# Will this change to a Trainium2 kernel pass its check?

The kernel runs 3 model parts in a row (pythia, gemma, granited) on the 8 cores of one Trainium2 chip. It is written with Tile and Bass and kept as a source tree under src/, which a build step joins into one file. The check builds it, runs it in the instruction-level simulator with the race detector on, and compares the outputs with a reference. The source before the change passes.

## The change

~~~diff
--- a/src/common/arena.py
+++ b/src/common/arena.py
@@ -1,8 +1,8 @@
-from src.common.env import F32
+from src.common.env import BF16, F32
 BANK = 2048
 KB = 1024
-CONSTS = {"common": (0, 3 * KB), "pythia": (3 * KB, 11 * KB), "gemma": (11 * KB, 28 * KB), "granited": (3 * KB, 11 * KB)}
-ACT0 = 28 * KB
+CONSTS = {"common": (0, 3 * KB), "pythia": (3 * KB, 12 * KB), "gemma": (12 * KB, 29 * KB), "granited": (3 * KB, 12 * KB)}
+ACT0 = 29 * KB
 X = ACT0
 NT = X + 26 * KB
 HA = NT + 20 * KB
@@ -25,7 +25,7 @@
         assert self.top[layer] <= CONSTS[layer][1], (name, self.top[layer])
         return self.sb(f"{layer}_{name}", shape, dtype, at)
 def bytes_of(shape, dtype):
-    size = 4 if dtype == F32 else 2
+    size = 2 if dtype == BF16 else 4
     for n in shape[1:]:
         size *= n
     return (size + 31) // 32 * 32
--- a/src/common/consts.py
+++ b/src/common/consts.py
@@ -1,4 +1,5 @@
-from src.common.env import ALU, BF16, F32, P
+from src.common import arena
+from src.common.env import ALU, BF16, F32, I32, P
 NEG = -1e30
 class Consts:
     def __init__(self, env):
@@ -13,17 +14,20 @@
         nc.gpsimd.memset(self.thirds[:], 0.0)
         nc.gpsimd.affine_select(out=self.thirds[:], in_=self.thirds[:], compare_op=ALU.not_equal, fill=1.0, base=0, pattern=[[0, 32], [-1, 3]], channel_multiplier=1)
         self.place = a.const("common", "place", [P, 8, P], BF16)
-        nc.gpsimd.memset(self.place[:], 0.0)
+        nc.vector.memset(self.place[:], 0.0)
+        gap = a.const("common", "gap", [P, 16], I32)
+        nc.gpsimd.iota(gap[:], pattern=[[-1, 16]], base=16, channel_multiplier=1)
+        nc.vector.tensor_single_scalar(out=gap[:], in_=gap[:], scalar=15, op=ALU.bitwise_and)
+        same = a.const("common", "same_p", [P, 16], BF16)
+        nc.vector.tensor_single_scalar(out=same[:], in_=gap[:], scalar=0.0, op=ALU.is_equal)
         for j in range(8):
-            for r in range(8):
-                step, first = (6, j) if j < 6 else (2, 90 + j)
-                cols = self.place[:, j, first : first + 16 * step - step + 1 : step]
-                nc.gpsimd.affine_select(out=cols, in_=cols, compare_op=ALU.not_equal, fill=1.0, base=-16 * r, pattern=[[-1, 16]], channel_multiplier=1)
-def to_owner_rows(env, vectors, raw_at):
+            step, first = (6, j) if j < 6 else (2, 90 + j)
+            nc.vector.tensor_copy(out=self.place[:, j, first : first + 16 * step - step + 1 : step], in_=same[:])
+def to_owner_rows(env, vectors, slot):
     nc, a = env.nc, env.arena
     raws = []
     for j, v in enumerate(vectors):
-        raw = a.sb(f"third_raw{j}", [3, 768], BF16, raw_at + 1536 * j)
+        raw = a.sb(f"third_raw{j}", [3, 768], BF16, arena.RECV + 1536 * (slot + j))
         nc.gpsimd.dma_start(out=raw[:], in_=v.rearrange("(q f) -> q f", q=3))
         raws.append(raw)
     out = []
--- a/src/common/env.py
+++ b/src/common/env.py
@@ -2,6 +2,7 @@
 from concourse import mybir
 BF16 = mybir.dt.bfloat16
 F32 = mybir.dt.float32
+I32 = mybir.dt.int32
 ALU = mybir.AluOpType
 ACT = mybir.ActivationFunctionType
 AXX = mybir.AxisListType.X
--- a/src/common/norm.py
+++ b/src/common/norm.py
@@ -1,6 +1,4 @@
-from concourse import mybir
-from src.common.env import ACT, ALU, P
-I32 = mybir.dt.int32
+from src.common.env import ACT, ALU, I32
 MAGIC = 1597463007.0
 STEPS = 3
 def rstd(env, out, mean_sq, eps, scratch):
--- a/src/common/stream.py
+++ b/src/common/stream.py
@@ -4,6 +4,8 @@
     def __init__(self, env, base=arena.RING, end=arena.RING_END):
         self.env, self.base, self.end = env, base, end
         self.at, self.count = base, 0
+    def rewind(self):
+        self.at = self.base
     def take(self, name, shape):
         size = 2
         for n in shape[1:]:
--- a/src/gemma/tables.py
+++ b/src/gemma/tables.py
@@ -1,12 +1,13 @@
+from src.common.arena import RECV
 from src.common.consts import NEG, to_owner_rows
 from src.common.env import ALU, BF16, F32, P
 from src.gemma import config as c
 def load(env):
     nc, a, i = env.nc, env.arena, env.ins
     st = env.state["gm"] = {}
-    for name in ("g_a", "g_a2", "g_m", "g_m2"):
+    for slot, name in enumerate(("g_a", "g_a2", "g_m", "g_m2")):
         st[name] = a.const("gemma", name, [c.ROWS, c.F], F32)
-        for h, ps in enumerate(to_owner_rows(env, [i[f"gemma_{name}"]], c.HA)):
+        for h, ps in enumerate(to_owner_rows(env, [i[f"gemma_{name}"]], 2 + slot)):
             nc.vector.tensor_single_scalar(out=st[name][:, 384 * h : 384 * h + 384], in_=ps[:], scalar=1.0, op=ALU.add)
     same = st["same"] = a.const("gemma", "same", [c.ROWS, 32, c.Q], F32)
     nc.gpsimd.memset(same[:], 1.0 / c.D)
@@ -18,7 +19,7 @@
     nc.gpsimd.affine_select(out=mask[:, 2], in_=mask[:, 2], compare_op=ALU.is_ge, fill=NEG, base=0, pattern=[[-1, P]], channel_multiplier=1)
     st["rot"] = []
     for name in ("gemma_cos", "gemma_sin"):
-        raw = a.sb("rot_raw", [P, 4, P], BF16, c.HA + 2048)
+        raw = a.sb("rot_raw", [P, 4, P], BF16, RECV + 9216)
         nc.gpsimd.dma_start(out=raw[:], in_=i[name].rearrange("(i p) c -> p i c", p=P))
         ps = env.state["tp"].next("rot_t", [P, 4, P], BF16)
         for j in range(4):
--- a/src/pythia/mlp.py
+++ b/src/pythia/mlp.py
@@ -19,24 +19,26 @@
         nc.scalar.activation(out=hid[:, m, :], in_=acc[:], func=ACT.Gelu_apprx_tanh, bias=st["py"]["b_up"][:, m : m + 1])
 def load_out(env):
     w_o, w_d, n = env.ins["pythia_w_o"], env.ins["pythia_w_down"], c.OUT_CHUNK
-    o = env.stream.load("py_o", [P, 3, c.D], lambda t: [(t[:, 0:2, :], w_o[0:256, :].rearrange("(k p) n -> p k n", p=P)), (t[0:64, 2, :], w_o[256:320, :])])
     def pieces(s):
         return lambda t: [(t[:], w_d[:, s * n : (s + 1) * n].rearrange("(k p) n -> p k n", p=P))]
-    return o, [env.stream.load("py_down", [P, c.FF // P, n], pieces(s)) for s in range(c.D // n)]
+    env.stream.rewind()
+    down = [env.stream.load("py_down", [P, c.FF // P, n], pieces(s)) for s in range(c.D // n)]
+    o = env.stream.load("py_o", [P, 3, c.D], lambda t: [(t[:, 0:2, :], w_o[0:256, :].rearrange("(k p) n -> p k n", p=P)), (t[0:64, 2, :], w_o[256:320, :])])
+    return o, down
 def out(env, half, weights):
     nc, st = env.nc, env.state
     w_o, w_d = weights
     part = env.arena.sb(f"part{half}", [P, 2, c.D], BF16, c.PART_AT[half])
     n, kf = c.OUT_CHUNK, c.FF // P
-    for a in range(2):
-        toks = slice(P * (2 * half + a), P * (2 * half + a) + P)
-        for s in range(c.D // n):
+    for s in range(c.D // n):
+        for a in range(2):
+            toks = slice(P * (2 * half + a), P * (2 * half + a) + P)
             acc = st["acc"].next("out_acc", [P, n])
             for k in range(kf):
                 nc.tensor.matmul(acc[:], lhsT=st["py_hid"][:, k, toks], rhs=w_d[s][:, k, :], start=k == 0, stop=False)
             for k, rows in enumerate((P, P, 64)):
                 nc.tensor.matmul(acc[:], lhsT=st["py_mixt"][0:rows, k, toks], rhs=w_o[0:rows, k, s * n : (s + 1) * n], start=False, stop=k == 2)
-            copy = nc.scalar.copy if s % 2 else nc.vector.tensor_copy
+            copy = nc.scalar.copy if a else nc.vector.tensor_copy
             copy(out=part[:, a, s * n : (s + 1) * n], in_=acc[:])
     return part
 
--- a/src/pythia/owner.py
+++ b/src/pythia/owner.py
@@ -9,9 +9,9 @@
     bias = env.arena.const("pythia", "ob", [P, F], F32)
     nc.gpsimd.memset(bias[96:128, :], 0.0)
     both = [i["pythia_b_o"], i["pythia_b_down"]]
-    for h, ps in enumerate(to_owner_rows(env, [v[0 : Q * F] for v in both], c.HA)):
+    for h, ps in enumerate(to_owner_rows(env, [v[0 : Q * F] for v in both], 0)):
         nc.vector.tensor_copy(out=bias[0:96, 384 * h : 384 * h + 384], in_=ps[:])
-    tail = env.arena.sb("tail_raw", [P, 2, TAIL], BF16, c.HA + 4096)
+    tail = env.arena.const("pythia", "tail_raw", [P, 2, TAIL], BF16)
     for j, v in enumerate(both):
         nc.gpsimd.dma_start(out=tail[96:128, j], in_=v[Q * F :].partition_broadcast(32))
     nc.gpsimd.tensor_tensor(out=bias[96:128, 0:TAIL], in0=tail[96:128, 0], in1=tail[96:128, 1], op=ALU.add)
--- a/src/schedule.py
+++ b/src/schedule.py
@@ -35,24 +35,25 @@
 def pythia(env):
     w_qkv = py_qkv.load_weights(env)
     py_front.run(env)
-    for half in range(2):
-        py_qkv.run(env, half, w_qkv)
+    py_qkv.run(env, 0, w_qkv)
+    py_owner.load_bias(env)
+    gm_tables.load(env)
+    py_qkv.run(env, 1, w_qkv)
     for i in range(4):
         py_attention.run(env, i)
     py_mlp.up(env, py_mlp.load_up(env))
-    py_owner.load_bias(env)
-    gm_tables.load(env)
     w_out = py_mlp.load_out(env)
     env.state["gm_h"] = []
+    xo = [py_owner.load_x(env, half) for half in range(2)]
     for half in range(2):
-        xo = py_owner.load_x(env, half)
         part = py_mlp.out(env, half, w_out)
-        yb = py_owner.run(env, half, part, xo)
+        yb = py_owner.run(env, half, part, xo[half])
         env.state["gm_h"].append(gm_owner.enter(env, half, yb))
         py_owner.publish(env, half, yb)
 def gemma(env):
     w_qkv = gm_qkv.load_weights(env)
     w_o = gm_mlp.load_o(env)
+    gr_tables.load(env)
     h2 = []
     for half in range(2):
         gm_qkv.run(env, half, env.state["gm_h"][half], w_qkv)
@@ -60,7 +61,6 @@
             gm_attention.run(env, i)
         part = gm_mlp.attention_out(env, half, w_o)
         h2.append(gm_owner.middle(env, half, part))
-    gr_tables.load(env)
     gm_mlp.gate_up(env, h2, gm_mlp.load_gate_up(env))
     w_down = gm_mlp.load_down(env)
     for half in range(2):
~~~

## Review

The diff moves memory addresses, load order and constants. This opens the arena file: where do RECV, HA, RING and the constant regions lie, and which regions overlap?

~~~text
$ cat -n src/common/arena.py | sed -n '1,60p'
1	from src.common.env import F32
2	BANK = 2048
3	KB = 1024
4	CONSTS = {"common": (0, 3 * KB), "pythia": (3 * KB, 11 * KB), "gemma": (11 * KB, 28 * KB), "granited": (3 * KB, 11 * KB)}
5	ACT0 = 28 * KB
6	X = ACT0
7	NT = X + 26 * KB
8	HA = NT + 20 * KB
9	G = HA + 20 * KB
10	RECV = G + 18 * KB
11	RING = RECV + 10 * KB
12	RING_END = 191 * KB
13	class Arena:
14	    def __init__(self, tc, stack):
15	        self.sbuf = stack.enter_context(tc.sbuf_pool(name="arena", bufs=1))
16	        self.psum = stack.enter_context(tc.psum_pool(name="banks", bufs=1))
17	        self.top = {layer: start for layer, (start, _) in CONSTS.items()}
18	    def sb(self, name, shape, dtype, at):
19	        return self.sbuf.tile(list(shape), dtype, name=name, tag=f"{name}@{at}", offset=at)
20	    def bank(self, name, bank, shape, dtype=F32):
21	        return self.psum.tile(list(shape), dtype, name=name, tag=f"{name}@{bank}", offset=bank * BANK)
22	    def const(self, layer, name, shape, dtype):
23	        at = self.top[layer]
24	        self.top[layer] = at + bytes_of(shape, dtype)
25	        assert self.top[layer] <= CONSTS[layer][1], (name, self.top[layer])
26	        return self.sb(f"{layer}_{name}", shape, dtype, at)
27	def bytes_of(shape, dtype):
28	    size = 4 if dtype == F32 else 2
29	    for n in shape[1:]:
30	        size *= n
31	    return (size + 31) // 32 * 32
32	class Banks:
33	    def __init__(self, arena, banks):
34	        self.arena, self.banks, self.turn = arena, banks, 0
35	    def next(self, name, shape, dtype=F32):
36	        bank = self.banks[self.turn % len(self.banks)]
37	        self.turn += 1
38	        return self.arena.bank(name, bank, shape, dtype)
~~~

The arena places tiles by fixed offsets: HA at 74 KB, RECV at 112 KB, RING at 122 KB before the change. The diff adds a rewind to the weight stream. This opens the stream: how does it take addresses, wrap, and choose a queue?

~~~text
$ cat -n src/common/stream.py | sed -n '1,50p'
1	from src.common import arena
2	from src.common.env import BF16
3	class Stream:
4	    def __init__(self, env, base=arena.RING, end=arena.RING_END):
5	        self.env, self.base, self.end = env, base, end
6	        self.at, self.count = base, 0
7	    def take(self, name, shape):
8	        size = 2
9	        for n in shape[1:]:
10	            size *= n
11	        size = (size + 31) // 32 * 32
12	        if self.at + size > self.end:
13	            self.at = self.base
14	        at, self.at = self.at, self.at + size
15	        self.count += 1
16	        return self.env.arena.sb(f"{name}_w{self.count}", shape, BF16, at)
17	    def load(self, name, shape, pieces):
18	        t = self.take(name, shape)
19	        for part, src in pieces(t):
20	            self.env.nc.sync.dma_start(out=part, in_=src)
21	        return t
~~~

Stream loads are issued on sync. The diff rewrites the placement matrix. This opens the constants: how is place built, and which PSUM pool does to_owner_rows draw on?

~~~text
$ cat -n src/common/consts.py | sed -n '1,50p'
1	from src.common.env import ALU, BF16, F32, P
2	NEG = -1e30
3	class Consts:
4	    def __init__(self, env):
5	        nc, a = env.nc, env.arena
6	        self.ident = a.const("common", "ident", [P, P], BF16)
7	        nc.gpsimd.memset(self.ident[:], 0.0)
8	        nc.gpsimd.affine_select(out=self.ident[:], in_=self.ident[:], compare_op=ALU.not_equal, fill=1.0, base=0, pattern=[[-1, P]], channel_multiplier=1)
9	        self.causal = a.const("common", "causal", [P, P], BF16)
10	        nc.gpsimd.memset(self.causal[:], 0.0)
11	        nc.gpsimd.affine_select(out=self.causal[:], in_=self.causal[:], compare_op=ALU.is_ge, fill=NEG, base=0, pattern=[[-1, P]], channel_multiplier=1)
12	        self.thirds = a.const("common", "thirds", [3, 32, 3], BF16)
13	        nc.gpsimd.memset(self.thirds[:], 0.0)
14	        nc.gpsimd.affine_select(out=self.thirds[:], in_=self.thirds[:], compare_op=ALU.not_equal, fill=1.0, base=0, pattern=[[0, 32], [-1, 3]], channel_multiplier=1)
15	        self.place = a.const("common", "place", [P, 8, P], BF16)
16	        nc.gpsimd.memset(self.place[:], 0.0)
17	        for j in range(8):
18	            for r in range(8):
19	                step, first = (6, j) if j < 6 else (2, 90 + j)
20	                cols = self.place[:, j, first : first + 16 * step - step + 1 : step]
21	                nc.gpsimd.affine_select(out=cols, in_=cols, compare_op=ALU.not_equal, fill=1.0, base=-16 * r, pattern=[[-1, 16]], channel_multiplier=1)
22	def to_owner_rows(env, vectors, raw_at):
23	    nc, a = env.nc, env.arena
24	    raws = []
25	    for j, v in enumerate(vectors):
26	        raw = a.sb(f"third_raw{j}", [3, 768], BF16, raw_at + 1536 * j)
27	        nc.gpsimd.dma_start(out=raw[:], in_=v.rearrange("(q f) -> q f", q=3))
28	        raws.append(raw)
29	    out = []
30	    for h in range(2):
31	        ps = env.state["tp"].next("third", [96, 384])
32	        for j, raw in enumerate(raws):
33	            nc.tensor.matmul(ps[:], lhsT=env.consts.thirds[:].rearrange("q t r -> q (t r)"), rhs=raw[:, 384 * h : 384 * h + 384], start=j == 0, stop=j == len(raws) - 1)
34	        out.append(ps)
35	    return out
36	def rows_to_columns(env, layer, sources):
37	    nc, a = env.nc, env.arena
38	    counts = [s.shape[0] // P for s in sources]
39	    total = sum(counts)
40	    rows = a.const(layer, "rows", [total, P], BF16)
41	    at = 0
42	    for s, n in zip(sources, counts):
43	        nc.scalar.dma_start(out=rows[at : at + n, :], in_=s.rearrange("(k p) -> k p", p=P))
44	        at += n
45	    ps = a.bank(f"{layer}_t", 4, [P, total], BF16)
46	    nc.tensor.transpose(ps[:], rows[:], env.consts.ident[:total, :total])
47	    cols = a.const(layer, "cols", [P, total], F32)
48	    nc.vector.tensor_copy(out=cols[:], in_=ps[:])
49	    return cols
~~~

place fits common. The schedule moves load_bias between the two halves of qkv and load_x ahead of the two out halves. This opens the owner file: which tiles and addresses do load_bias, load_x, run and publish use?

~~~text
$ cat -n src/pythia/owner.py | sed -n '1,70p'
1	from concourse import bass
2	from src.common import exchange, owner
3	from src.common.consts import to_owner_rows
4	from src.common.env import ALU, BF16, CORES, F32, P
5	from src.pythia import config as c
6	Q, F, TAIL = 3, 768, 256
7	def load_bias(env):
8	    nc, i = env.nc, env.ins
9	    bias = env.arena.const("pythia", "ob", [P, F], F32)
10	    nc.gpsimd.memset(bias[96:128, :], 0.0)
11	    both = [i["pythia_b_o"], i["pythia_b_down"]]
12	    for h, ps in enumerate(to_owner_rows(env, [v[0 : Q * F] for v in both], c.HA)):
13	        nc.vector.tensor_copy(out=bias[0:96, 384 * h : 384 * h + 384], in_=ps[:])
14	    tail = env.arena.sb("tail_raw", [P, 2, TAIL], BF16, c.HA + 4096)
15	    for j, v in enumerate(both):
16	        nc.gpsimd.dma_start(out=tail[96:128, j], in_=v[Q * F :].partition_broadcast(32))
17	    nc.gpsimd.tensor_tensor(out=bias[96:128, 0:TAIL], in0=tail[96:128, 0], in1=tail[96:128, 1], op=ALU.add)
18	    env.state["py"]["out_bias"] = bias
19	def load_x(env, half):
20	    nc = env.nc
21	    xo = env.arena.sb(f"xo{half}", [P, F], BF16, c.OWN_AT[half])
22	    nc.gpsimd.memset(xo[96:128, :], 0.0)
23	    src = env.ins["pythia_x"].rearrange("(i a r p) c -> i a r p c", i=2, a=2, r=CORES)
24	    for a in range(2):
25	        rows = src[half, a, bass.ds(env.pid, 1)].rearrange("o p c -> (o p) c")
26	        for q in range(Q):
27	            nc.gpsimd.dma_start(out=xo[a * Q + q : 96 : 2 * Q, :], in_=rows[:, q * F : q * F + F])
28	        nc.gpsimd.dma_start(out=xo[96 + a : 128 : 2, 0:TAIL], in_=rows[:, Q * F :])
29	    return xo
30	def run(env, half, part, xo):
31	    nc, at = env.nc, c.OWN_AT[half]
32	    x = env.arena.sb(f"xof{half}", [P, F], F32, at + 3072)
33	    nc.gpsimd.tensor_tensor(out=x[:], in0=xo[:], in1=env.state["py"]["out_bias"][:], op=ALU.add)
34	    yb = env.arena.sb(f"y0b{half}", [P, F], BF16, at + 6144)
35	    nc.gpsimd.memset(yb[96:128, :], 0.0)
36	    recv = exchange.to_owners(env, part, half)
37	    for h, ps in enumerate(owner.sum_rows(env, recv, TAIL)):
38	        rows, cols = (P, slice(0, TAIL)) if h == 0 else (96, slice(384, 768))
39	        nc.vector.tensor_tensor(out=yb[0:rows, cols], in0=ps[0:rows, 0 : cols.stop - cols.start], in1=x[0:rows, cols], op=ALU.add)
40	        if h == 0:
41	            nc.vector.tensor_tensor(out=yb[0:96, TAIL:384], in0=ps[0:96, TAIL:], in1=x[0:96, TAIL:384], op=ALU.add)
42	    return yb
43	def publish(env, half, yb):
44	    nc = env.nc
45	    every = nc.dram_tensor(f"y0_all{half}", [CORES, P, F], BF16)
46	    exchange.gather(env, every[:, :, :], yb[:], "R p f -> S R p f", "out")
47	    out = env.outs[0].rearrange("(i a r p) c -> i a r p c", i=2, a=2, r=CORES)
48	    for a in range(2):
49	        main = every[:, 0:96, :].rearrange("r (p a q) f -> a r p q f", a=2, q=Q)
50	        tail = every[:, 96:128, 0:TAIL].rearrange("r (p a) f -> a r p f", a=2)
51	        nc.sync.dma_start(out=out[half, a, :, :, 0 : Q * F].rearrange("r p (q f) -> r p q f", q=Q), in_=main[a])
52	        nc.sync.dma_start(out=out[half, a, :, :, Q * F :], in_=tail[a])
~~~

Points to weigh: RECV scratch against collectives, ring rewind, the xo loads at X, tail_raw size. What are the pythia sizes?

~~~text
$ cat -n src/pythia/config.py | sed -n '1,40p'
1	from src.common.arena import G, HA, NT, X
2	T, D, HEADS, HD, FF = 512, 2560, 4, 80, 1280
3	ROT = 20
4	EPS = 1e-5
5	SCALE = 0.111803399
6	KT = D // 128
7	QKV = 3 * HEADS * HD
8	HALVES = 2
9	OUT_CHUNK = 512
10	QKV_AT = G
11	QKT_AT = G + 7680
12	P_AT = [X, X + 1024]
13	PT_AT = [X + 2048, X + 3072]
14	MIXN_AT = [X + 4096, X + 4736]
15	HID_AT = HA
16	MIXT_AT = HA + 10240
17	PART_AT = [NT, NT + 10240]
18	ROT_AT = [X + 5376, X + 6656]
19	OWN_AT = [X, X + 13 * 1024]
20	SHARD = {
21	    "pythia_w_q": (None, ("core_a", "core_b", "hbm")),
22	    "pythia_b_q": (("core_a", "core_b", "hbm"),),
23	    "pythia_w_k": (None, ("core_a", "core_b", "hbm")),
24	    "pythia_b_k": (("core_a", "core_b", "hbm"),),
25	    "pythia_w_v": (None, ("core_a", "core_b", "hbm")),
26	    "pythia_b_v": (("core_a", "core_b", "hbm"),),
27	    "pythia_w_o": (("core_a", "core_b", "hbm"), None),
28	    "pythia_w_up": (None, ("core_a", "core_b", "hbm")),
29	    "pythia_b_up": (("core_a", "core_b", "hbm"),),
30	    "pythia_w_down": (("core_a", "core_b", "hbm"), None),
31	}
~~~

The diff moves the scratch of the gemma tables to RECV. This opens the file: what are the shapes of its constants, which scratch do they use, and which engine writes each?

~~~text
$ cat -n src/gemma/tables.py | sed -n '1,35p'
1	from src.common.consts import NEG, to_owner_rows
2	from src.common.env import ALU, BF16, F32, P
3	from src.gemma import config as c
4	def load(env):
5	    nc, a, i = env.nc, env.arena, env.ins
6	    st = env.state["gm"] = {}
7	    for name in ("g_a", "g_a2", "g_m", "g_m2"):
8	        st[name] = a.const("gemma", name, [c.ROWS, c.F], F32)
9	        for h, ps in enumerate(to_owner_rows(env, [i[f"gemma_{name}"]], c.HA)):
10	            nc.vector.tensor_single_scalar(out=st[name][:, 384 * h : 384 * h + 384], in_=ps[:], scalar=1.0, op=ALU.add)
11	    same = st["same"] = a.const("gemma", "same", [c.ROWS, 32, c.Q], F32)
12	    nc.gpsimd.memset(same[:], 1.0 / c.D)
13	    nc.gpsimd.affine_select(out=same[:], in_=same[:], compare_op=ALU.is_ge, fill=0.0, base=0, pattern=[[-c.Q, 32], [0, c.Q]], channel_multiplier=1)
14	    nc.gpsimd.affine_select(out=same[:], in_=same[:], compare_op=ALU.is_ge, fill=0.0, base=c.Q - 1, pattern=[[c.Q, 32], [0, c.Q]], channel_multiplier=-1)
15	    mask = st["mask"] = a.const("gemma", "mask", [P, 3, P], F32)
16	    nc.gpsimd.memset(mask[:], 0.0)
17	    nc.gpsimd.affine_select(out=mask[:, 0], in_=mask[:, 0], compare_op=ALU.is_gt, fill=NEG, base=0, pattern=[[1, P]], channel_multiplier=-1)
18	    nc.gpsimd.affine_select(out=mask[:, 2], in_=mask[:, 2], compare_op=ALU.is_ge, fill=NEG, base=0, pattern=[[-1, P]], channel_multiplier=1)
19	    st["rot"] = []
20	    for name in ("gemma_cos", "gemma_sin"):
21	        raw = a.sb("rot_raw", [P, 4, P], BF16, c.HA + 2048)
22	        nc.gpsimd.dma_start(out=raw[:], in_=i[name].rearrange("(i p) c -> p i c", p=P))
23	        ps = env.state["tp"].next("rot_t", [P, 4, P], BF16)
24	        for j in range(4):
25	            nc.tensor.transpose(ps[:, j, :], raw[:, j, :], env.consts.ident[:])
26	        t = a.const("gemma", name, [P, c.T], BF16)
27	        nc.vector.tensor_copy(out=t[:], in_=ps[:].rearrange("p i t -> p (i t)"))
28	        st["rot"].append(t)
29	    st["small"] = a.const("gemma", "small", [P, 4, 5], F32)
~~~

The owner run calls exchange.to_owners and owner.sum_rows. This opens the exchange: where does the receive tile lie, and how are the collectives issued?

~~~text
$ cat -n src/common/exchange.py | sed -n '1,50p'
1	from src.common import arena
2	from src.common.env import BF16, GROUPS, P
3	def gather(env, out, src, pattern, stream=None, **sizes):
4	    with env.tc.collective(replica_groups=GROUPS, shared_outs=[out], sems=1, stream=stream) as cc:
5	        (recv,) = cc.sems
6	        inc = cc.remote_dma_broadcast_einops(out, src, remote_sem=recv, repeat=pattern, sizes=sizes)
7	        cc.wait_inc(recv, inc, acquire=[out])
8	def scatter(env, out, src, pattern, stream=None, **sizes):
9	    with env.tc.collective(replica_groups=GROUPS, shared_outs=[out], sems=1, stream=stream) as cc:
10	        (recv,) = cc.sems
11	        inc = cc.remote_dma_broadcast_einops(out, src, remote_sem=recv, rearrange=pattern, sizes=sizes)
12	        cc.wait_inc(recv, inc, acquire=[out])
13	def to_owners(env, part, stream):
14	    recv = env.arena.sb("recv", list(part.shape), BF16, arena.RECV)
15	    scatter(env, recv[:], part[:], "R (S p) a c -> S (R p) a c", stream)
16	    return recv
~~~

RECV holds one exchange tile and the old scratch lay at HA, under hid. How do docs/ describe what happens when a tile is placed at an offset where another tile still lives?

~~~text
$ grep -rnE 'offset=|overlap|releas' docs
(library or docs, not printed)
~~~

The exchange lines showed a scatter into recv at RECV with a stream argument. Where does the Tile library decide releases, overlaps and order between tiles of a pool?

~~~text
$ grep -rnE 'offset|overlap|def .*release|deadlock|priority' lib/concourse/tile.py
(library or docs, not printed)
~~~

The file docs/trainium-docs/programming-models/02-tile.md has a section on tile offsets. What does Tile wait for when offset tiles overlap?

~~~text
$ cat -n docs/trainium-docs/programming-models/02-tile.md | sed -n '25,100p'
(library or docs, not printed)
~~~

The earlier grep in lib/concourse/tile.py pointed to line 2354, on the barrier step that carries the shared access patterns. How does the barrier release the shared bytes, and how is it ordered against earlier tiles there, as third_raw now is under recv?

~~~text
$ cat -n lib/concourse/tile.py | sed -n '2340,2419p'
(library or docs, not printed)
~~~

In lib/concourse/tile.py, the docstring lines 2353 to 2355 say that, except on HBM pairs, the first barrier step alone carries the shared buffers and has high priority; on HBM pairs both steps have it and the second carries them. Its order against third_raw was not shown in code, and the iota restrictions were not shown either, so both are weighed as open. How does the changed kernel come out?

## Verdict

1. The change moves load_bias and the gemma tables between the qkv halves, with scratch at RECV instead of HA except tail_raw, now a pythia constant. It moves the granited tables ahead of the gemma halves, loads both xo tiles before the two out halves, rewinds the ring and rebuilds place.
2. RECV: six rows of 1536 bytes end at 9216, and rot_raw adds 1024, giving 10240, the 10 KB before RING. By Tile's page, a tile placed by offset gets its first write after the last use of whatever tiles were written there before it. Whether the high-priority entry signal keeps that order for recv was not read in code; likely it does.
3. Ring: after the rewind, five down slabs of 10240 and o of 15360 end at 66560, under 69632. They are traced after up, so their loads wait for the older slabs.
4. X: xo0 overlaps p, written earlier, and waits. xo1 starts at 13312.
5. Constants: common holds 256 + 256 + 192 + 2048 + 64 + 32 = 2848 of 3072 bytes. Pythia gains 1024 for tail_raw and 1024 of room. The granited tables are traced after the last read of out_bias.
6. place: (p - t + 16) & 15 is zero exactly where p equals 16r + t, as before. The iota rules remain open.
7. The heaviest risk is a wait cycle at RECV; the writes follow one another there and no last use seen needs a later tile at RECV, so the kernel likely passes.

Forecast: passes.

## The check

~~~text
tile_stack_pythia_gemma_granited.py: 27 modules, 1091 lines
Relative error of output 0 in the simulator: 3.958e-03
Relative error of output 1 in the simulator: 6.305e-03
Relative error of output 2 in the simulator: 7.582e-03
1 passed
~~~

## What the pass rests on

The check passed with relative errors of 3.958e-03, 6.305e-03 and 7.582e-03. It did not show why. The two xo loads are now traced together after the attention loop, and xo0 shares the first 1536 bytes of X with p. What happens if they are traced before it?

The place of the xo loads after the attention loop guards the bytes at X. xo0 lies on bytes 0 to 1535 from X and the p tiles on 0 to 1023 or 1024 to 2047, so xo0's first write waits for their last use. Traced before attention, xo0 takes the bytes first and keeps them until py_owner.run of half 0. The first write of p should then wait for that read. That read makes xof0, the sum of xo0 and out_bias. xof0 starts at X + 3072, on bytes of PT_AT[1] and MIXN_AT, which attention uses, so its first write should wait for tiles that are made from p. The build should find no order.

~~~diff
--- a/src/schedule.py
+++ b/src/schedule.py
@@ -39,12 +39,12 @@
     py_owner.load_bias(env)
     gm_tables.load(env)
     py_qkv.run(env, 1, w_qkv)
+    xo = [py_owner.load_x(env, half) for half in range(2)]
     for i in range(4):
         py_attention.run(env, i)
     py_mlp.up(env, py_mlp.load_up(env))
     w_out = py_mlp.load_out(env)
     env.state["gm_h"] = []
-    xo = [py_owner.load_x(env, half) for half in range(2)]
     for half in range(2):
         part = py_mlp.out(env, half, w_out)
         yb = py_owner.run(env, half, part, xo[half])
~~~

The build likely stops with a deadlock of Tile's scheduler on tile slots: p at X waits for the release of xo0, and that release likely comes only after the attention that needs p.

~~~text
tile_stack_pythia_gemma_granited.py: 27 modules, 1091 lines
E   concourse.bass_interp.DeadlockException: Deadlock detected!
E   Tile granited_rot_raw_1743 (needed by I-1744, InstDMACopy from src/granited/tables.py:38) is waiting for a slot of tag 'granited_rot_raw@3456' of pool 'arena' (bufs=1); live tiles on the bytes of that tag's free slots: pythia_cols_153.
E   Tile granited_sel_1754 (needed by I-1755, InstMemset from src/granited/tables.py:42) is waiting for a slot of tag 'granited_sel@3520' of pool 'arena' (bufs=1); live tiles on the bytes of that tag's free slots: pythia_cols_153.
E   Tile py_down_w13_1274 (needed by I-1275, InstDMACopy from src/common/stream.py:22) is waiting for a slot of tag 'py_down_w13@156672' of pool 'arena' (bufs=1); live tiles on the bytes of that tag's free slots: py_up_w5_1037.
E   Tile py_down_w14_1276 (needed by I-1277, InstDMACopy from src/common/stream.py:22) is waiting for a slot of tag 'py_down_w14@166912' of pool 'arena' (bufs=1); live tiles on the bytes of that tag's free slots: py_up_w5_1037, py_up_w6_1039.
E   Tile py_o_w15_1278 (needed by I-1279, InstDMACopy from src/common/stream.py:22) is waiting for a slot of tag 'py_o_w15@177152' of pool 'arena' (bufs=1); live tiles on the bytes of that tag's free slots: py_up_w6_1039, py_up_w7_1041.
E   Tile recv_1658 (needed by I-1660, InstRemoteDMABroadcastHostgenTriggerAnt from src/common/exchange.py:9) is waiting for a slot of tag 'recv@115712' of pool 'arena' (bufs=1); all of that tag's slots are held by recv_1436.
E   Tile s_782 (needed by I-783, InstMatmult from src/pythia/attention.py:14) is waiting for a slot of tag 's@6' of pool 'banks' (bufs=1); all of that tag's slots are held by s_758.
E   Tile s_794 (needed by I-795, InstMatmult from src/pythia/attention.py:14) is waiting for a slot of tag 's@7' of pool 'banks' (bufs=1); all of that tag's slots are held by s_770.
E   Tile p_763 (needed by I-764, InstActivation from src/pythia/attention.py:19) is waiting for a slot of tag 'p@29696' of pool 'arena' (bufs=1); live tiles on the bytes of that tag's free slots: xo0_735.
E   Tile p_775 (needed by I-776, InstActivation from src/pythia/attention.py:19) is waiting for a slot of tag 'p@30720' of pool 'arena' (bufs=1); live tiles on the bytes of that tag's free slots: xo0_735.
E   Tile py_down_w10_1268 (needed by I-1269, InstDMACopy from src/common/stream.py:22) is waiting for a slot of tag 'py_down_w10@125952' of pool 'arena' (bufs=1); live tiles on the bytes of that tag's free slots: py_up_w8_1043.
E   Tile py_down_w11_1270 (needed by I-1271, InstDMACopy from src/common/stream.py:22) is waiting for a slot of tag 'py_down_w11@136192' of pool 'arena' (bufs=1); live tiles on the bytes of that tag's free slots: py_up_w9_1045.
E   If the tiles on a line above must be live at the same time, raise bufs= for their tag or give some of them another tag.
E   If tiles on the same bytes must be live at the same time, give one of them other bytes, for example with offset= or a larger ring window.
Core 0 deadlocked waiting for tile slot granited_rot_raw_1743 (space=SB, bytes=4096, tag=Some("granited_rot_raw@3456_arena_102")) in I-1744
Core 0 deadlocked waiting for tile slot granited_rot_raw_1743 (space=SB, bytes=4096, tag=Some("granited_rot_raw@3456_arena_102")) in I-1745
Core 0 deadlocked waiting for tile slot granited_rot_raw_1743 (space=SB, bytes=4096, tag=Some("granited_rot_raw@3456_arena_102")) in I-1746
Core 0 deadlocked waiting for tile slot granited_rot_raw_1743 (space=SB, bytes=4096, tag=Some("granited_rot_raw@3456_arena_102")) in I-1747
Core 0 deadlocked waiting for tile slot granited_rot_raw_1743 (space=SB, bytes=4096, tag=Some("granited_rot_raw@3456_arena_102")) in I-1748
Core 0 deadlocked waiting for tile slot granited_rot_raw_1743 (space=SB, bytes=4096, tag=Some("granited_rot_raw@3456_arena_102")) in I-1749
Core 0 deadlocked waiting for tile slot granited_rot_raw_1743 (space=SB, bytes=4096, tag=Some("granited_rot_raw@3456_arena_102")) in I-1750
Core 0 deadlocked waiting for tile slot granited_rot_raw_1743 (space=SB, bytes=4096, tag=Some("granited_rot_raw@3456_arena_102")) in I-1751
Core 0 deadlocked waiting for tile slot granited_sel_1754 (space=SB, bytes=131072, tag=Some("granited_sel@3520_arena_102")) in I-1755
Core 0 deadlocked waiting for tile slot py_down_w13_1274 (space=SB, bytes=1310720, tag=Some("py_down_w13@156672_arena_102")) in I-1275
Core 0 deadlocked waiting for tile slot py_down_w14_1276 (space=SB, bytes=1310720, tag=Some("py_down_w14@166912_arena_102")) in I-1277
Core 0 deadlocked waiting for tile slot py_o_w15_1278 (space=SB, bytes=1966080, tag=Some("py_o_w15@177152_arena_102")) in I-1279
Core 0 deadlocked waiting for tile slot py_o_w15_1278 (space=SB, bytes=1966080, tag=Some("py_o_w15@177152_arena_102")) in I-1280
Core 0 deadlocked waiting for tile slot recv_1658 (space=SB, bytes=1310720, tag=Some("recv@115712_arena_102")) in I-1660
Core 0 deadlocked waiting for tile slot s_782 (space=PSUM, bytes=262144, tag=Some("s@6_banks_105")) in I-783
Core 0 deadlocked waiting for tile slot s_794 (space=PSUM, bytes=262144, tag=Some("s@7_banks_105")) in I-795
Core 0 deadlocked waiting for tile slot p_763 (space=SB, bytes=131072, tag=Some("p@29696_arena_102")) in I-764
Core 0 deadlocked waiting for tile slot p_775 (space=SB, bytes=131072, tag=Some("p@30720_arena_102")) in I-776
Core 0 deadlocked waiting for tile slot py_down_w10_1268 (space=SB, bytes=1310720, tag=Some("py_down_w10@125952_arena_102")) in I-1269
Core 0 deadlocked waiting for tile slot py_down_w11_1270 (space=SB, bytes=1310720, tag=Some("py_down_w11@136192_arena_102")) in I-1271
(cores stuck: [0]; every core's waits and its program are in check.log)
1 failed
~~~

## Why

In src/schedule.py the changed kernel traces both py_owner.load_x calls after the attention loop, so xo0, on the first 1536 bytes of X, comes after the p tiles at X and X + 1024. The try that moved both loads ahead of that loop was stopped at the build by Tile's scheduler: p_763 and p_775 waited for slots on bytes where xo0_735 was live. What kept xo0 live is not isolated: the add that reads it writes xof0, partly on PT_AT[1], but the output does not list xof0, and xo1 moved too. The runs do not isolate the scratch at RECV, the rewind, place or the moved tables. In these runs, tracing the load of xo0 after the attention whose p tiles share its bytes held, and tracing it before failed.

Read before the verdict: src/common/arena.py:1-60, src/common/stream.py:1-50, src/common/consts.py:1-50, src/pythia/owner.py:1-70, src/pythia/config.py:1-40, src/gemma/tables.py:1-35, src/common/exchange.py:1-50, docs/trainium-docs/programming-models/02-tile.md:25-100, lib/concourse/tile.py:2340-2419.
